# Will this change to a Trainium2 kernel pass its check?

The kernel runs 3 model parts in a row (ditl, mixerb, mamba370) on the 8 cores of one Trainium2 chip. It is written with Tile and Bass and kept as a source tree under src/, which a build step joins into one file. The check builds it, runs it in the instruction-level simulator with the race detector on, and compares the outputs with a reference. The source before the change passes.

## The change

~~~diff
--- a/src/ditl/norm2.py
+++ b/src/ditl/norm2.py
@@ -7,6 +7,7 @@
 def emit(k, c, half, bs, bt):
     t, p = k.t, k.pe
     g = lambda n: getattr(t, n + str(half))
+    k.dve.wait_ge(*c.rows_norm)
     ownernorm.scaled(k, c, g("x1")[:], g("nrs")[:], t.mrows[:, SCALE2, :], t.mrows[:, SHIFT2, :], g("h2c")[:], g("h2n")[:], bs)
     p.wait_ge(k.DVE, c.dve)
     p.wait_ge(*c.bank[bt])
--- a/src/ditl/oproj.py
+++ b/src/ditl/oproj.py
@@ -22,8 +22,8 @@
     v.tensor_tensor(getattr(t, f"xb{half}")[:], f32(k, bank, 256), t.mrows[:, GATE1_BIAS, :], ALU.add).then_inc(k.DVE, 1)
     c.dve += 1
     c.bank[bank] = (k.DVE, c.dve)
-def emit(k, c, half, bt, bo):
-    t, p, v, p0, a0, d0 = k.t, k.pe, k.dve, c.pe, c.act, c.dve
+def emit(k, c, half, bt, bo, between=None):
+    t, p, v, p0, a0 = k.t, k.pe, k.dve, c.pe, c.act
     g = lambda n: getattr(t, n + str(half))
     p.wait_ge(*c.bank[bt])
     for i in range(2):
@@ -33,6 +33,11 @@
         p.transpose(bf16(k, bt)[:, i * 128:i * 128 + 128], g("mixR")[:, i, :], t.id[:]).then_inc(k.PE, 1)
         k.act.wait_ge(k.PE, p0 + 1 + i)
         k.act.copy(g("mixT")[:, :, 16 * i:16 * i + 16], bf16(k, bt)[:, i * 128:i * 128 + 128].rearrange("p (r a) -> p r a", a=16)).then_inc(k.ACT, 1)
+    c.pe, c.act = p0 + 2, a0 + 2
+    c.bank[bt] = (k.ACT, a0 + 2)
+    if between:
+        between(k, c)
+    d0 = c.dve
     wait(k, p, cfg.L_WO)
     p.wait_ge(k.ACT, a0 + 2)
     p.wait_ge(*c.bank[bo])
@@ -40,11 +45,12 @@
         for q in range(4):
             mm = p.matmul(k.banks[32 * q:32 * q + 32, bo, :256], lhsT=g("mixT")[:, r, :], rhs=t.wo[:, r, q * 256:q * 256 + 256], start=r == 0, stop=r == 7)
     mm.then_inc(k.PE, 1)
-    v.wait_ge(k.PE, p0 + 3)
+    c.pe += 1
+    v.wait_ge(k.PE, c.pe)
     v.tensor_tensor(g("x1")[:], f32(k, bo, 256), t.mrows[:, GATE1, :], ALU.mult).then_inc(k.DVE, 1)
     v.wait_ge(k.DVE, d0 + 1)
     v.scalar_tensor_tensor(g("x1")[:], g("x1")[:], 1.0, g("xb")[:], ALU.mult, ALU.add, accum_out=g("nss")[:, 0:1]).then_inc(k.DVE, 1)
-    c.pe, c.act, c.dve = p0 + 3, a0 + 2, d0 + 2
+    c.dve = d0 + 2
     ownernorm.squares(k, c, g("x1")[:], g("nss"), g("nsq")[:])
-    c.bank[bt], c.bank[bo] = (k.ACT, a0 + 2), (k.DVE, d0 + 1)
+    c.bank[bo] = (k.DVE, d0 + 1)
 
--- a/src/main.py
+++ b/src/main.py
@@ -13,11 +13,11 @@
     spec |= {"mamba370_w_z": cols, "mamba370_dt_bias": vec, "mamba370_a_log": vec, "mamba370_skip": vec,
              "mamba370_w_dt": cols, "mamba370_g_o": vec, "mamba370_w_o": rows}
     return spec
-def store(nc, dst, full):
+def store(nc, dst, full, last=None):
     dst = dst.rearrange("(i p) (q c) -> p q i c", p=128, c=256)
     src = full[:].rearrange("p (q i) c -> p q i c", i=2)
-    for i in range(2):
-        nc.sync.dma_start(out=dst[:, :, i, :], in_=src[:, :, i, :])
+    for i, queue in enumerate((nc.sync, last or nc.sync)):
+        queue.dma_start(out=dst[:, :, i, :], in_=src[:, :, i, :])
 def tile_stack_ditl_mixerb_mamba370_kernel(tc, ins, outs):
     nc = tc.nc
     with arena.open_arena(nc, schedule.REGIONS) as (t, banks):
@@ -29,5 +29,5 @@
         store(nc, outs[0][256:512, :], t.y0f1)
         store(nc, outs[0][0:256, :], t.y0f0)
         store(nc, outs[1], t.y1f)
-        store(nc, outs[2], t.y2f)
+        store(nc, outs[2], t.y2f, nc.scalar)
 
--- a/src/schedule.py
+++ b/src/schedule.py
@@ -105,22 +105,25 @@
     own = c.pe
     mod.gathered(k, c)
     qkv.queries(k, c)
-    mod.along_rows(k, c, mod.GATE1, 2)
-    rows1 = (k.ACT, c.act)
-    oproj.prepare(k, c, 1, 3, own, rows1)
-    mod.along_rows(k, c, mod.SCALE2, 5)
-    oproj.emit(k, c, 1, 5, 3)
-    warm.spin(k, c, 2, 1)
+    warm.spin(k, c, 3, 1)
+    def first_gate(k, c):
+        mod.along_rows(k, c, mod.GATE1, 2)
+        c.rows1 = (k.ACT, c.act)
+        oproj.prepare(k, c, 1, 3, own, c.rows1)
+    oproj.emit(k, c, 1, 5, 4, first_gate)
+    mod.along_rows(k, c, mod.SCALE2, 6)
+    c.rows_norm = (k.ACT, c.act)
+    warm.spin(k, c, 1, 1)
     norm2.statistics(k, c, 1, 2)
     norm2.emit(k, c, 1, 2, 5)
     attention.prepare(k, c, 0)
     oproj.own_rows(k, c, 0, 5)
-    oproj.prepare(k, c, 0, 5, c.pe, rows1)
+    oproj.prepare(k, c, 0, 5, c.pe, c.rows1)
     mod.along_rows(k, c, mod.GATE2, 6)
     c.rows2 = (k.ACT, c.act)
     finish.prepare(k, c, 1)
     attention.transposes(k, c)
-    warm.spin(k, c, 6, 5)
+    warm.spin(k, c, 3, 5)
     mlp.up(k, c, 1, (2, 3))
     hid = c.hid
     attention.results(k, c, 0)
@@ -203,6 +206,8 @@
     conv.silu(k, c, t.sT[:, put, :], 0, conv.BANK[put])
     conv.silu(k, c, t.sT[:, get, :], 1, conv.BANK[get])
     ready = c.dve
+    gate.tanh(k, c, 0)
+    gate.silu(k, c, 0)
     decay.fades(k, c, 0, 5)
     decay.spread(k, c, 6)
     conv.taps(k, c, v0)
@@ -223,10 +228,8 @@
     decay.fades(k, c, 1, 6)
     link.link(k, c, 0)
     link.values(k, c, 2)
-    gate.tanh(k, c, 0)
     gate.tanh(k, c, 1)
     link.link(k, c, 1)
-    gate.silu(k, c, 0)
     gate.silu(k, c, 1)
     mix.mix(k, c, 0, 3)
     mix.mix(k, c, 1, 4)
~~~

## Review

The diff moves the gate-one rows inside oproj.emit through a callback, changes banks 3 to 4 and 5 to 6, and moves gate.tanh and gate.silu earlier. From the hunk header at line 105 of src/schedule.py: what stands before and after the moved calls, and which banks do neighbouring calls use?

~~~text
$ cat -n src/schedule.py | sed -n '75,154p'
75	    norm1.stats(k, c, 3)
76	    mod.product(k, c, t.wmA, 2, dcfg.L_WMA, 4)
77	    at = c.pe
78	    mod.columns(k, c, dcfg.L_WMA, t.vrowA2[:], t.vcolA[:, 8:10], 5)
79	    k.dve.wait_ge(k.DVE, c.dve)
80	    mod.send(k, c, t.mineA, t.mA, t.vcolA[:, dcfg.BMA:dcfg.BMA + 2], 4, at, "modA")
81	    warm.spin(k, c, 2, 7)
82	    norm1.scale(k, c, 2, g + 1, None)
83	    norm1.scale(k, c, 3, g + 2, k.act)
84	    norm1.copy_on_dve(k, c, 2)
85	    mod.columns(k, c, dcfg.L_VB, t.vrowB[:], t.vcolB[:, 0:22], 5)
86	    c.vcolB = c.dve
87	    warm.spin(k, c, 2, 7)
88	    norm1.modulate(k, c)
89	    qkv.keys_and_queries(k, c)
90	    qkv.values(k, c, (0,))
91	    attention.scores(k, c, 1)
92	    qkv.values(k, c, (1, 2, 3))
93	    attention.weigh(k, c, 1, second_modulation, qkv.copy_values)
94	def second_modulation(k, c):
95	    t = k.t
96	    mod.product(k, c, t.wmB, 4, dcfg.L_WMB, 0)
97	    c.mod_read = c.pe
98	    mod.columns(k, c, dcfg.L_WMB, t.vrowB2[:], t.vcolB[:, 22:26], 1)
99	    k.dve.wait_ge(k.DVE, c.dve)
100	    mod.send(k, c, t.mineB, t.mB, t.vcolB[:, dcfg.BMB:dcfg.BMB + 4], 0, c.mod_read, "modB")
101	def ditl_back(k, c):
102	    bfold.constants(k, c)
103	    warm.spin(k, c, 2, 5)
104	    oproj.own_rows(k, c, 1, 3)
105	    own = c.pe
106	    mod.gathered(k, c)
107	    qkv.queries(k, c)
108	    mod.along_rows(k, c, mod.GATE1, 2)
109	    rows1 = (k.ACT, c.act)
110	    oproj.prepare(k, c, 1, 3, own, rows1)
111	    mod.along_rows(k, c, mod.SCALE2, 5)
112	    oproj.emit(k, c, 1, 5, 3)
113	    warm.spin(k, c, 2, 1)
114	    norm2.statistics(k, c, 1, 2)
115	    norm2.emit(k, c, 1, 2, 5)
116	    attention.prepare(k, c, 0)
117	    oproj.own_rows(k, c, 0, 5)
118	    oproj.prepare(k, c, 0, 5, c.pe, rows1)
119	    mod.along_rows(k, c, mod.GATE2, 6)
120	    c.rows2 = (k.ACT, c.act)
121	    finish.prepare(k, c, 1)
122	    attention.transposes(k, c)
123	    warm.spin(k, c, 6, 5)
124	    mlp.up(k, c, 1, (2, 3))
125	    hid = c.hid
126	    attention.results(k, c, 0)
127	    mlp.down(k, c, 1, 0, hid, (0, 1))
128	    mlp.down(k, c, 1, 1, hid, (4, 5))
129	    mfold.columns(k, c, 6)
130	    mfold.token_rows(k, c, 0, 2)
131	    oproj.emit(k, c, 0, 7, 6)
132	    finish.emit(k, c, 1, 1)
133	    finish.send(k, c, 1)
134	def mixer(k, c):
135	    t = k.t
136	    x, sums, full, arrival = t.y01[:96, :], t.yss1[:96, :], t.y0f1, k.X.y01
137	    for b in mcfg.BLOCKS:
138	        half0 = c.squared
139	        token_norm.emit(k, c, b, x, sums, 3)
140	        if b == 0:
141	            c.squared = half0
142	            norm2.statistics(k, c, 0, 2)
143	            norm2.emit(k, c, 0, 2, 7)
144	            finish.prepare(k, c, 0)
145	            mfold.bias(k, c, 0, 5)
146	            mfold.gain(k, c, 0)
147	            warm.spin(k, c, 3, 0)
148	        else:
149	            mlp.down(k, c, 0, 0, c.hid0, (2, 3))
150	            mfold.bias(k, c, 1, 5)
151	            mfold.gain(k, c, 1)
152	            bfold.vectors(k, c, 4)
153	            bfold.diagonals(k, c)
154	            bfold.weights(k, c)
~~~

Those lines show oproj.own_rows in bank 3, the old order of GATE1 rows in bank 2 and SCALE2 rows in bank 5, and norm2.emit called for both halves, lines 115 and 143. The changed calls rest on mod.along_rows and on mrows: which lines across src/ define, write and read mrows, and where do the along_rows and spin definitions sit?

~~~text
$ grep -rnE 'mrows|def along_rows|along_rows\(|def spin|rows_norm|rows1|SCALE2|SHIFT2' src
src/ditl/config.py:6:GATE1, SHIFT2, SCALE2, GATE2 = 0, 8, 16, 24
src/ditl/norm2.py:3:from src.ditl.modulation import SCALE2, SHIFT2
src/ditl/norm2.py:10:    ownernorm.scaled(k, c, g("x1")[:], g("nrs")[:], t.mrows[:, SCALE2, :], t.mrows[:, SHIFT2, :], g("h2c")[:], g("h2n")[:], bs)
src/ditl/plan.py:13:    ("mcols", [128, 6, 8], F32), ("mhl", [128, 2, 6, 8], BF16), ("mrows", [128, 6, 256], F32), ("pick", [128, 48], BF16),
src/ditl/finish.py:8:    v.tensor_tensor(getattr(t, f"xb2{half}")[:], getattr(t, f"x1{half}")[:], t.mrows[:, GATE2_BIAS, :], ALU.add).then_inc(k.DVE, 1)
src/ditl/finish.py:15:    v.tensor_tensor(g("x2")[:], f32(k, bank, 256), t.mrows[:, GATE2, :], ALU.mult).then_inc(k.DVE, 1)
src/ditl/modulation.py:48:GATE1, GATE1_BIAS, SCALE2, SHIFT2, GATE2, GATE2_BIAS = range(6)
src/ditl/modulation.py:57:    v.tensor_scalar(t.mcols[:, SCALE2, :], at(cfg.SCALE2), 1.0, None, ALU.add).then_inc(k.DVE, 1)
src/ditl/modulation.py:58:    v.tensor_copy(t.mcols[:, SHIFT2, :], at(cfg.SHIFT2)).then_inc(k.DVE, 1)
src/ditl/modulation.py:66:def along_rows(k, c, first, bank):
src/ditl/modulation.py:80:    k.act.copy(t.mrows[:, first:first + 2, :].rearrange("p n c -> p (n c)"), f32(k, bank)).then_inc(k.ACT, 1)
src/ditl/oproj.py:22:    v.tensor_tensor(getattr(t, f"xb{half}")[:], f32(k, bank, 256), t.mrows[:, GATE1_BIAS, :], ALU.add).then_inc(k.DVE, 1)
src/ditl/oproj.py:44:    v.tensor_tensor(g("x1")[:], f32(k, bo, 256), t.mrows[:, GATE1, :], ALU.mult).then_inc(k.DVE, 1)
src/schedule.py:108:    mod.along_rows(k, c, mod.GATE1, 2)
src/schedule.py:109:    rows1 = (k.ACT, c.act)
src/schedule.py:110:    oproj.prepare(k, c, 1, 3, own, rows1)
src/schedule.py:111:    mod.along_rows(k, c, mod.SCALE2, 5)
src/schedule.py:118:    oproj.prepare(k, c, 0, 5, c.pe, rows1)
src/schedule.py:119:    mod.along_rows(k, c, mod.GATE2, 6)
src/common/warm.py:2:def spin(k, c, n, bank):
~~~

The grep showed mrows written at line 80 of src/ditl/modulation.py by k.act.copy and read at finish.py 8 and 15, norm2.py 10, oproj.py 22 and 44. From along_rows at line 66: which waits and increments stand in it, does it need c.pe and c.act, and which bank state does it leave?

~~~text
$ cat -n src/ditl/modulation.py | sed -n '24,84p'
24	    wait(k, k.pe, load)
25	    k.pe.wait_ge(*c.bank[bank])
26	    k.pe.transpose(bf16(k, bank, n), src, k.t.id[:n, :n]).then_inc(k.PE, 1)
27	    k.dve.wait_ge(k.PE, c.pe + 1)
28	    k.dve.tensor_copy(dst, bf16(k, bank, n)).then_inc(k.DVE, 1)
29	    c.pe, c.dve = c.pe + 1, c.dve + 1
30	    c.bank[bank] = (k.DVE, c.dve)
31	def product(k, c, w, n, load, bank):
32	    wait(k, k.pe, load)
33	    k.pe.wait_ge(k.DVE, c.sc)
34	    k.pe.wait_ge(*c.bank[bank])
35	    for m in range(n):
36	        for kk in range(8):
37	            mm = k.pe.matmul(f32(k, bank)[:, m:m + 1], lhsT=w[:, kk, m * 128:m * 128 + 128], rhs=k.t.sc[:, kk:kk + 1], start=kk == 0, stop=kk == 7)
38	    mm.then_inc(k.PE, 1)
39	    c.pe += 1
40	def send(k, c, mine, every, bias, bank, at, name):
41	    n = mine.shape[1]
42	    k.dve.wait_ge(k.PE, at)
43	    k.dve.tensor_tensor(mine[:], f32(k, bank, n), bias, ALU.add).then_inc(k.DVE, 1)
44	    c.dve += 1
45	    c.bank[bank] = (k.DVE, c.dve)
46	    k.pool.wait_ge(k.DVE, c.dve)
47	    exchange.gather_slots(k, c, every[:], mine[:], name)
48	GATE1, GATE1_BIAS, SCALE2, SHIFT2, GATE2, GATE2_BIAS = range(6)
49	def gathered(k, c):
50	    t, v, d0 = k.t, k.dve, c.dve
51	    mB = t.mB[:].rearrange("p r n -> p (r n)")
52	    at = lambda j: mB[:, j:j + 8]
53	    v.wait_ge(k.X.modB, exchange.ARRIVED)
54	    v.wait_ge(k.DVE, c.vcolB)
55	    v.tensor_copy(t.mcols[:, GATE1, :], at(cfg.GATE1)).then_inc(k.DVE, 1)
56	    v.tensor_tensor(t.mcols[:, GATE1_BIAS, :], at(cfg.GATE1), t.vcolB[:, cfg.BO:cfg.BO + 8], ALU.mult).then_inc(k.DVE, 1)
57	    v.tensor_scalar(t.mcols[:, SCALE2, :], at(cfg.SCALE2), 1.0, None, ALU.add).then_inc(k.DVE, 1)
58	    v.tensor_copy(t.mcols[:, SHIFT2, :], at(cfg.SHIFT2)).then_inc(k.DVE, 1)
59	    v.tensor_copy(t.mcols[:, GATE2, :], at(cfg.GATE2)).then_inc(k.DVE, 1)
60	    v.tensor_tensor(t.mcols[:, GATE2_BIAS, :], at(cfg.GATE2), t.vcolB[:, cfg.BDN:cfg.BDN + 8], ALU.mult).then_inc(k.DVE, 1)
61	    v.wait_ge(k.DVE, d0 + 6)
62	    v.tensor_copy(t.mhl[:, 0], t.mcols[:]).then_inc(k.DVE, 1)
63	    v.wait_ge(k.DVE, d0 + 7)
64	    v.tensor_tensor(t.mhl[:, 1], t.mcols[:], t.mhl[:, 0], ALU.subtract).then_inc(k.DVE, 1)
65	    c.dve = c.mcols = d0 + 8
66	def along_rows(k, c, first, bank):
67	    t = k.t
68	    k.pe.wait_ge(k.DVE, c.mcols)
69	    k.pe.wait_ge(*c.bank[bank])
70	    for n in range(2):
71	        for f in range(2):
72	            at = n * 256 + f * 128
73	            for term in range(2):
74	                for q in range(4):
75	                    col = t.mhl[:, term, first + n, 2 * q + f:2 * q + f + 1]
76	                    mm = k.pe.matmul(k.banks[32 * q:32 * q + 32, bank, at:at + 128], lhsT=col.to_broadcast([128, 32]), rhs=t.id[:], start=term == 0, stop=term == 1)
77	    mm.then_inc(k.PE, 1)
78	    c.pe += 1
79	    k.act.wait_ge(k.PE, c.pe)
80	    k.act.copy(t.mrows[:, first:first + 2, :].rearrange("p n c -> p (n c)"), f32(k, bank)).then_inc(k.ACT, 1)
81	    c.act += 1
82	    c.bank[bank] = (k.ACT, c.act)
~~~

Lines 66-82 of src/ditl/modulation.py take one PE and one ACT increment, wait for bank state, and leave the bank at the ACT count. From the changed file src/ditl/oproj.py: how do own_rows, prepare and emit use banks and counts, and can the callback's PE counts shift the later waits?

~~~text
$ cat -n src/ditl/oproj.py | sed -n '1,52p'
1	from src.common import exchange, ownernorm
2	from src.common.kit import ALU, bf16, f32
3	from src.common.stream import wait
4	from src.ditl import config as cfg
5	from src.ditl.modulation import GATE1, GATE1_BIAS
6	def own_rows(k, c, half, bank):
7	    t, p = k.t, k.pe
8	    wait(k, p, cfg.L_PICK)
9	    p.wait_ge(k.DVE, c.blank)
10	    p.wait_ge(*c.bank[bank])
11	    for n in cfg.L_X:
12	        wait(k, p, n)
13	    for i in range(2):
14	        for q in range(4):
15	            mm = p.matmul(k.banks[32 * q:32 * q + 32, bank, :256], lhsT=t.pick[:, 16 - 16 * i:48 - 16 * i], rhs=t.x[:, 2 * half + i, q * 256:q * 256 + 256], start=i == 0, stop=i == 1)
16	    mm.then_inc(k.PE, 1)
17	    c.pe += 1
18	def prepare(k, c, half, bank, at, rows):
19	    t, v = k.t, k.dve
20	    v.wait_ge(k.PE, at)
21	    v.wait_ge(*rows)
22	    v.tensor_tensor(getattr(t, f"xb{half}")[:], f32(k, bank, 256), t.mrows[:, GATE1_BIAS, :], ALU.add).then_inc(k.DVE, 1)
23	    c.dve += 1
24	    c.bank[bank] = (k.DVE, c.dve)
25	def emit(k, c, half, bt, bo):
26	    t, p, v, p0, a0, d0 = k.t, k.pe, k.dve, c.pe, c.act, c.dve
27	    g = lambda n: getattr(t, n + str(half))
28	    p.wait_ge(*c.bank[bt])
29	    for i in range(2):
30	        p.wait_ge(getattr(k.X, f"mix{half}{'ab'[i]}"), exchange.ARRIVED)
31	        if i == 1:
32	            p.wait_ge(k.ACT, a0 + 1)
33	        p.transpose(bf16(k, bt)[:, i * 128:i * 128 + 128], g("mixR")[:, i, :], t.id[:]).then_inc(k.PE, 1)
34	        k.act.wait_ge(k.PE, p0 + 1 + i)
35	        k.act.copy(g("mixT")[:, :, 16 * i:16 * i + 16], bf16(k, bt)[:, i * 128:i * 128 + 128].rearrange("p (r a) -> p r a", a=16)).then_inc(k.ACT, 1)
36	    wait(k, p, cfg.L_WO)
37	    p.wait_ge(k.ACT, a0 + 2)
38	    p.wait_ge(*c.bank[bo])
39	    for r in range(8):
40	        for q in range(4):
41	            mm = p.matmul(k.banks[32 * q:32 * q + 32, bo, :256], lhsT=g("mixT")[:, r, :], rhs=t.wo[:, r, q * 256:q * 256 + 256], start=r == 0, stop=r == 7)
42	    mm.then_inc(k.PE, 1)
43	    v.wait_ge(k.PE, p0 + 3)
44	    v.tensor_tensor(g("x1")[:], f32(k, bo, 256), t.mrows[:, GATE1, :], ALU.mult).then_inc(k.DVE, 1)
45	    v.wait_ge(k.DVE, d0 + 1)
46	    v.scalar_tensor_tensor(g("x1")[:], g("x1")[:], 1.0, g("xb")[:], ALU.mult, ALU.add, accum_out=g("nss")[:, 0:1]).then_inc(k.DVE, 1)
47	    c.pe, c.act, c.dve = p0 + 3, a0 + 2, d0 + 2
48	    ownernorm.squares(k, c, g("x1")[:], g("nss"), g("nsq")[:])
49	    c.bank[bt], c.bank[bo] = (k.ACT, a0 + 2), (k.DVE, d0 + 1)
~~~

Lines 6-49 of src/ditl/oproj.py, before the change, show own_rows leaving c.bank unset, prepare waiting on rows and emit taking d0 at line 26; the diff takes d0 after the callback, so xb and PE counts follow c. From the last hunk in src/schedule.py: where do gate.tanh and gate.silu now stand, and what uses ready, v0 and the banks around them?

~~~text
$ cat -n src/schedule.py | sed -n '155,234p'
155	        token_mix.emit(k, c, b, full, arrival)
156	        warm.spin(k, c, 7, 2)
157	        channel_norm.emit(k, c, b)
158	        warm.spin(k, c, 2, 2)
159	        channel_mlp.emit(k, c, b)
160	        if b == 0:
161	            mlp.up(k, c, 0, (4, 5))
162	            c.hid0 = c.hid
163	            mfold.token_rows(k, c, 1, 2)
164	        else:
165	            mlp.down(k, c, 0, 1, c.hid0, (4, 5))
166	        channel_mlp.owner(k, c, b, 3)
167	        x, sums = getattr(t, f"xn{b}")[:], getattr(t, f"xss{b}")[:]
168	        full, arrival = (t.xA, t.y1f)[b], getattr(k.X, f"xn{b}")
169	        if b == 0:
170	            channel_mlp.send(k, c, b, full)
171	    return x
172	def mamba(k, c, x):
173	    t = k.t
174	    c.projected, c.kept, c.tapped, c.tanh, c.gated, c.gz, c.spread, c.faded = ({} for _ in range(8))
175	    put, get, (v0, v1) = bcfg.PUT, bcfg.GET, bcfg.VAL
176	    rms.emit(k, c, x, t.xss1[:, 1:2], 3, 4)
177	    channel_mlp.send(k, c, 1, t.y1f)
178	    bout.residual(k, c, x)
179	    bfold.rates(k, c)
180	    finish.emit(k, c, 0, 6)
181	    finish.send(k, c, 0)
182	    warm.spin(k, c, 8, 1)
183	    decay.columns(k, c)
184	    conv.project(k, c, put)
185	    decay.rows(k, c)
186	    conv.project(k, c, get)
187	    conv.project(k, c, v0)
188	    conv.keep_on_act(k, c, put)
189	    decay.exponential(k, c)
190	    conv.keep_on_act(k, c, get)
191	    decay.softplus(k, c)
192	    conv.taps(k, c, put)
193	    conv.taps(k, c, get)
194	    conv.project(k, c, v1)
195	    gate.project(k, c, 0)
196	    decay.running(k, c)
197	    decay.spread(k, c, 5)
198	    decay.negative(k, c)
199	    conv.keep_on_dve(k, c, v0)
200	    conv.keep_on_dve(k, c, v1)
201	    conv.tanh(k, c, 0, conv.BANK[put], c.tapped[put])
202	    conv.tanh(k, c, 1, conv.BANK[get], c.tapped[get])
203	    conv.silu(k, c, t.sT[:, put, :], 0, conv.BANK[put])
204	    conv.silu(k, c, t.sT[:, get, :], 1, conv.BANK[get])
205	    ready = c.dve
206	    decay.fades(k, c, 0, 5)
207	    decay.spread(k, c, 6)
208	    conv.taps(k, c, v0)
209	    conv.taps(k, c, v1)
210	    decay.fades(k, c, 0, 6)
211	    link.product(k, c, 1, ready)
212	    link.quarter(k, c, 1)
213	    decay.mask_second(k, c, 5)
214	    conv.tanh(k, c, 2, conv.BANK[v0], c.tapped[v0])
215	    conv.tanh(k, c, 3, conv.BANK[v1], c.tapped[v1])
216	    conv.silu(k, c, t.sT[:, v0, :], 2, conv.BANK[v0])
217	    conv.silu(k, c, t.sT[:, v1, :], 3, conv.BANK[v1])
218	    ready = c.dve
219	    gate.project(k, c, 1)
220	    decay.fades(k, c, 1, 5)
221	    decay.mask_second(k, c, 6)
222	    link.transposes(k, c, 2, ready)
223	    decay.fades(k, c, 1, 6)
224	    link.link(k, c, 0)
225	    link.values(k, c, 2)
226	    gate.tanh(k, c, 0)
227	    gate.tanh(k, c, 1)
228	    link.link(k, c, 1)
229	    gate.silu(k, c, 0)
230	    gate.silu(k, c, 1)
231	    mix.mix(k, c, 0, 3)
232	    mix.mix(k, c, 1, 4)
233	    mix.gated(k, c, 0, 3, c.pe - 1)
234	    mix.gated(k, c, 1, 4, c.pe)
~~~

Lines 195-234 show gate.project(0) at 195 and gate.tanh and gate.silu of index 0 at 226 and 229; the diff moves both to after 205, ahead of decay.fades, link.product and the conv.tanh calls at 214 and 215. From these names: where are gate's tiles and its counts c.gz, c.tanh and c.gated written?

~~~text
$ grep -rnE 'c\.(gz|gated|tanh|tapped|faded|spread)\b|"(gz|tg|gate|thG|th|sz|zT|zs|tz|sg|gT)[A-Za-z0-9]*"|def (tanh|silu|project|scaled|squares|spin|open_arena|wait)\(|(at|SBUF|REGIONS) *= *' src
src/ditl/plan.py:11:    ("sg", [128, 8], F32), ("sc", [128, 8], BF16), ("mineA", [128, 2], F32), ("mA", [128, 8, 2], F32), ("mineB", [128, 4], F32), ("mB", [128, 8, 4], F32),
src/ditl/modulation.py:52:    at = lambda j: mB[:, j:j + 8]
src/ditl/modulation.py:72:            at = n * 256 + f * 128
src/mixerb/plan.py:8:WEIGHTS = of_block(0) + of_block(1) + [("vrowM", [40, 128], BF16), ("vcolM", [128, 40], F32), ("tgb", [96, 4, 256], BF16)]
src/mixerb/plan.py:11:    ("tsq", [96, 256], BF16), ("tmid", [96, 256], F32), ("th", [96, 256], BF16), ("hA", [128, 6, 256], BF16), ("xA", [128, 6, 256], BF16), ("tg", [128, 3, 768], BF16), ("x1b", [128, 2, 768], BF16),
src/mixerb/fold.py:13:        at = cfg.PER_BLOCK * b + cfg.BC
src/schedule.py:19:REGIONS = [RA, RL, RT, RO, RF, R0, R1, RM, R2, R3, RB]
src/schedule.py:21:            "th0", "th1", "c0a", "c0b", "c1a", "c1b", "xn0", "xn1", "xT", "ba", "bb", "y2"]
src/schedule.py:31:    k.at = stream.table([len(b) for b in static])
src/schedule.py:77:    at = c.pe
src/schedule.py:174:    c.projected, c.kept, c.tapped, c.tanh, c.gated, c.gz, c.spread, c.faded = ({} for _ in range(8))
src/schedule.py:201:    conv.tanh(k, c, 0, conv.BANK[put], c.tapped[put])
src/schedule.py:202:    conv.tanh(k, c, 1, conv.BANK[get], c.tapped[get])
src/schedule.py:214:    conv.tanh(k, c, 2, conv.BANK[v0], c.tapped[v0])
src/schedule.py:215:    conv.tanh(k, c, 3, conv.BANK[v1], c.tapped[v1])
src/common/warm.py:2:def spin(k, c, n, bank):
src/common/arena.py:23:def open_arena(nc, regions):
src/common/stream.py:18:def wait(k, engine, n):
src/common/ownernorm.py:2:def squares(k, c, x, sums, scratch):
src/common/ownernorm.py:23:def scaled(k, c, x, rs, gain, shift, mid, out, bank):
src/common/exchange.py:12:    send(k, c, out, src, name, repeat=SPREAD, sizes={"a": 16})
src/common/exchange.py:14:    send(k, c, out, src, name, repeat=SLOTS)
src/mamba370/mix.py:18:    k.dve.wait_ge(k.DVE, c.gz[pr])
src/mamba370/mix.py:25:def squares(k, c, bank):
src/mamba370/link.py:18:    k.dve.wait_ge(k.ACT, c.faded[i])
src/mamba370/link.py:29:            at = 256 * i + 128 * pr
src/mamba370/decay.py:83:    c.spread[b] = c.pe
src/mamba370/decay.py:86:    k.act.wait_ge(k.PE, c.spread[b])
src/mamba370/decay.py:89:        h, at = 2 * (b - 5) + m, 256 * m + 128 * i
src/mamba370/decay.py:92:    c.faded[i] = c.act
src/mamba370/decay.py:100:    c.spread[b] = c.pe
src/mamba370/gate.py:4:def project(k, c, pr):
src/mamba370/gate.py:10:    c.gated[pr] = c.pe
src/mamba370/gate.py:11:def tanh(k, c, pr):
src/mamba370/gate.py:12:    conv.tanh(k, c, 4 + pr, BANK[pr], c.gated[pr])
src/mamba370/gate.py:13:def silu(k, c, pr):
src/mamba370/gate.py:15:    c.gz[pr] = c.dve
src/mamba370/plan.py:9:FADES = [("D", [128, 4, 384], BF16), ("sg2", [128, 6, 256], F32), ("sT", [128, 4, 256], BF16), ("link", [128, 4, 384], BF16)]
src/mamba370/plan.py:15:    ("Gm", [128, 384], BF16), ("vdt", [128, 2, 4, 64], BF16), ("gz", [128, 2, 256], BF16),
src/mamba370/conv.py:5:def project(k, c, ch):
(48 lines in all)
~~~

That grep showed gate.tanh calling conv.tanh with index 4 plus pr, sg2 holding six slots, and gz as its own tile in src/mamba370/plan.py. Since norm2.emit gains k.dve.wait_ge(*c.rows_norm) before ownernorm.scaled: which engine reads the gain and shift rows, and which ACT count does statistics leave?

~~~text
$ cat -n src/common/ownernorm.py | sed -n '1,45p'
1	from src.common.kit import ACT, ALU, f32
2	def squares(k, c, x, sums, scratch):
3	    k.act.wait_ge(k.DVE, c.dve)
4	    k.act.activation(scratch, x, ACT.Square, accum_out=sums[:, 1:2]).then_inc(k.ACT, 1)
5	    k.pool.wait_ge(k.DVE, c.dve)
6	    k.pool.tensor_scalar(sums[:, 2:3], sums[:, 0:1], -1.0, None, ALU.mult).then_inc(k.POOL, 1)
7	    c.act, c.pool = c.act + 1, c.pool + 1
8	    c.squared = (c.act, c.pool)
9	def stats(k, c, sums, var, rs, fold, bank):
10	    n, p = sums.shape[0], k.pe
11	    ps = f32(k, bank, 3, n)
12	    p.wait_ge(*c.bank[bank])
13	    p.matmul(ps, lhsT=k.t.epsr[:, 0:n], rhs=k.t.epsr[:, 128:131], start=True, stop=False)
14	    p.wait_ge(k.ACT, c.squared[0])
15	    p.wait_ge(k.POOL, c.squared[1])
16	    p.matmul(ps, lhsT=fold, rhs=sums, start=False, stop=True).then_inc(k.PE, 1)
17	    k.dve.wait_ge(k.PE, c.pe + 1)
18	    k.dve.tensor_scalar(var, ps[:, 2:3], ps[:, 0:1], ps[:, 1:2], ALU.mult, ALU.add).then_inc(k.DVE, 1)
19	    k.pool.wait_ge(k.DVE, c.dve + 1)
20	    k.pool.tensor_tensor(rs, var, k.t.mhalf[:n, 0:1], ALU.pow).then_inc(k.POOL, 1)
21	    c.dve, c.pe, c.pool = c.dve + 1, c.pe + 1, c.pool + 1
22	    c.rs[bank] = c.pool
23	def scaled(k, c, x, rs, gain, shift, mid, out, bank):
24	    v, d0, n = k.dve, c.dve, x.shape[0]
25	    v.scalar_tensor_tensor(mid, x, f32(k, bank, 1, n), gain, ALU.subtract, ALU.mult).then_inc(k.DVE, 1)
26	    v.wait_ge(k.DVE, d0 + 1)
27	    v.wait_ge(k.POOL, c.rs[bank])
28	    v.scalar_tensor_tensor(out, mid, rs, shift, ALU.mult, ALU.add).then_inc(k.DVE, 1)
29	    c.dve = d0 + 2
30	    c.bank[bank] = (k.DVE, d0 + 1)
~~~

Lines 23-28 of src/common/ownernorm.py read gain and shift on k.dve, behind the added rows_norm wait; squares leaves ACT and POOL counts. From REGIONS in src/schedule.py, line 19, and sg2 and gz in the plan: which arena regions hold FADES and gz, and what lies there earlier?

~~~text
$ cat -n src/schedule.py | sed -n '1,74p'
1	from src.common import exchange, setup, stream, warm
2	from src.common.arena import end_of
3	from src.common.exchange import ARRIVED, LEFT
4	from src.common.kit import ALU, start_counts
5	from src.ditl import attention, config as dcfg, finish, mlp, modulation as mod, norm1, norm2, oproj, plan as dplan, qkv
6	from src.mamba370 import config as bcfg, conv, decay, fold as bfold, gate, link, mix, out as bout, plan as bplan, rms
7	from src.mixerb import channel_mlp, channel_norm, config as mcfg, fold as mfold, plan as mplan, token_mix, token_norm
8	RA = (0, dplan.MODULATION)
9	RL = (0, bplan.LATE)
10	RT = (6144, mplan.ROWS)
11	RO = (end_of(RA), dplan.OUT)
12	RF = (RO[0], bplan.FADES)
13	R0 = (end_of(RO), setup.REGION + dplan.WEIGHTS + dplan.SMALL)
14	R1 = (end_of(R0), dplan.EARLY)
15	RM = (end_of(R0), mplan.ACTS)
16	R2 = (max(end_of(R1), end_of(RM)), dplan.of_half(1) + dplan.of_half(0))
17	R3 = (end_of(R2), dplan.RESULT + mplan.WEIGHTS + bplan.WEIGHTS)
18	RB = (R2[0], bplan.ACTS)
19	REGIONS = [RA, RL, RT, RO, RF, R0, R1, RM, R2, R3, RB]
20	ARRIVALS = ["first", "modA", "modB", "mix1a", "mix1b", "mix0a", "mix0b", "h21", "h20", "rs1a", "rs1b", "rs0a", "rs0b", "y01", "y00",
21	            "th0", "th1", "c0a", "c0b", "c1a", "c1b", "xn0", "xn1", "xT", "ba", "bb", "y2"]
22	GATES = ["modA", "mix1b", "h21"]
23	def all_loads(k, pid):
24	    block0, block1 = mcfg.loads(k)
25	    return dcfg.loads(k, pid) + block0 + block1[:2] + bcfg.loads(k, pid) + block1[2:]
26	def emit(k):
27	    c = start_counts(k)
28	    c.wcu, c.turned1 = [0, 0], [0] * 4
29	    t = k.t
30	    static = all_loads(k, 0)
31	    k.at = stream.table([len(b) for b in static])
32	    stream.issue(k, k.act, static, 0, dcfg.ON_ACT)
33	    stream.issue(k, k.sp, static, dcfg.ON_ACT, dcfg.L_WMA)
34	    pid = k.sp.partition_id()
35	    bundles = all_loads(k, pid)
36	    def load(first, last, behind):
37	        k.sp.wait_ge(getattr(k.L, behind), LEFT)
38	        stream.issue(k, k.sp, bundles, first, last)
39	    stream.issue(k, k.sp, bundles, dcfg.L_WMA, dcfg.L_WV)
40	    ditl_front(k, c)
41	    k.sp.wait_ge(k.DVE, c.ident)
42	    load(dcfg.L_WV, dcfg.L_WUP, "modA")
43	    load(dcfg.L_WUP, dcfg.END, "mix1b")
44	    ditl_back(k, c)
45	    k.sp.wait_ge(k.PE, c.mod_read)
46	    load(mcfg.FIRST, mcfg.SECOND, "h21")
47	    x = mixer(k, c)
48	    k.sp.wait_ge(k.X.th0, ARRIVED)
49	    stream.issue(k, k.sp, bundles, mcfg.SECOND, len(bundles))
50	    mamba(k, c, x)
51	    e = k.pool
52	    for n in ("first", "y01", "y00", "xn1", "y2"):
53	        e.wait_ge(getattr(k.X, n), ARRIVED)
54	    e.wait_ge(k.sent, c.sent)
55	    e.wait_ge(k.DVE, c.dve)
56	    e.wait_ge(k.ACT, c.act)
57	    e.wait_ge(k.PE, c.pe)
58	    e.nop().then_inc(k.end, 1)
59	    stored = {"y0f1": "y01", "y0f0": "y00", "y1f": "xn1", "y2f": "y2"}
60	    done = {(getattr(k.X, x), ARRIVED): [getattr(t, n)[:]] for n, x in stored.items()}
61	    done[(k.end, 1)] = [getattr(t, n)[:] for n in vars(t) if n not in stored] + [k.banks[:]]
62	    return done
63	def ditl_front(k, c):
64	    t = k.t
65	    setup.first(k, c)
66	    exchange.gather_slots(k, c, t.heard[:2], t.mhalf[:2], "first")
67	    setup.rest(k, c)
68	    mod.silu_cond(k, c)
69	    norm1.stats_on_act(k, c, 0)
70	    norm1.stats(k, c, 1)
71	    g = c.pool
72	    norm1.stats(k, c, 2)
73	    norm1.scale(k, c, 0, g - 1, k.act, ALU.add)
74	    norm1.scale(k, c, 1, g, k.act)
~~~

Lines 8-19 of src/schedule.py lay RF (FADES) over RO (dplan.OUT) and RB (bplan.ACTS) over R2 (dplan.of_half), and lines 51-62 end with k.end and stored. From the plan names: which tiles and byte sizes lie in OUT, FADES, of_half and RESULT, so that sg2 slot 4 can be placed?

~~~text
$ grep -rnE '\], (F32|BF16)\)|^[A-Z]+ = .*(\[\(|of_block|of_half)|^def (of_half|of_block|end_of|size)' src
src/ditl/plan.py:2:MODULATION = [("wmA", [128, 8, 256], BF16), ("wmB", [128, 8, 512], BF16)]
src/ditl/plan.py:4:    ("wq", [128, 8, 128], BF16), ("wk", [128, 8, 128], BF16),
src/ditl/plan.py:5:    ("wv", [128, 8, 128], BF16), ("wup", [128, 8, 512], BF16), ("wdn", [128, 4, 1024], BF16),
src/ditl/plan.py:7:OUT = [("wo", [128, 8, 1024], BF16)]
src/ditl/plan.py:8:EARLY = [("x", [128, 4, 1024], BF16), ("xh", [128, 4, 1024], BF16), ("hT", [128, 8, 512], BF16)]
src/ditl/plan.py:10:    ("vrowA", [8, 128], BF16), ("vrowA2", [2, 128], BF16), ("vrowB", [22, 128], BF16), ("vrowB2", [4, 128], BF16), ("bv", [1, 128], BF16), ("vcolA", [128, 10], F32), ("vcolB", [128, 26], F32),
src/ditl/plan.py:11:    ("sg", [128, 8], F32), ("sc", [128, 8], BF16), ("mineA", [128, 2], F32), ("mA", [128, 8, 2], F32), ("mineB", [128, 4], F32), ("mB", [128, 8, 4], F32),
src/ditl/plan.py:12:    ("g1", [128, 8], F32), ("st", [128, 4, 2, 6], F32), ("mv", [128, 4, 2], F32), ("ve", [128, 4], F32), ("rs", [128, 4], F32),
src/ditl/plan.py:13:    ("mcols", [128, 6, 8], F32), ("mhl", [128, 2, 6, 8], BF16), ("mrows", [128, 6, 256], F32), ("pick", [128, 48], BF16),
src/ditl/plan.py:14:    ("bq8", [128, 1], F32), ("qT", [128, 512], BF16), ("kT", [128, 512], BF16), ("val", [128, 4, 128], BF16),
src/ditl/plan.py:15:    ("pr", [128, 4, 512], BF16), ("pT", [128, 2, 2, 4, 128], BF16),
src/ditl/plan.py:17:def of_half(h):
src/ditl/plan.py:19:        ("mx", [128, 4], F32), ("sm", [128, 4], F32), ("rc", [128, 4], F32), ("mix", [128, 2, 128], BF16), ("mixR", [128, 2, 128], BF16),
src/ditl/plan.py:20:        ("mixT", [128, 8, 32], BF16), ("xb", [128, 256], F32), ("x1", [128, 256], F32), ("xb2", [128, 256], F32), ("nss", [128, 3], F32), ("nsq", [128, 256], BF16),
src/ditl/plan.py:21:        ("nvar", [128, 1], F32), ("nrs", [128, 1], F32), ("h2c", [128, 256], F32), ("h2n", [128, 256], BF16), ("h2T", [128, 8, 32], BF16),
src/ditl/plan.py:22:        ("h2", [128, 8, 256], BF16), ("hid", [128, 4, 2, 128], BF16), ("part", [128, 2, 1024], BF16), ("recv", [128, 2, 1024], BF16),
src/ditl/plan.py:23:        ("x2", [128, 256], F32), ("y0", [128, 256], BF16), ("yss", [128, 3], F32))]
src/ditl/plan.py:24:RESULT = [("y0f1", [128, 8, 256], BF16), ("y0f0", [128, 8, 256], BF16)]
src/mixerb/plan.py:2:def of_block(b):
src/mixerb/plan.py:4:        ("wtu", [128, 2, 384], BF16), ("wtd", [128, 3, 256], BF16), ("wcu", [128, 6, 384], BF16), ("wcd", [128, 3, 768], BF16),
src/mixerb/plan.py:5:        ("bcd", [1, 768], BF16), ("bcb", [128, 6], BF16), ("bupf", [128, 3], F32),
src/mixerb/plan.py:6:        ("tvar", [96, 1], F32), ("trs", [96, 1], F32), ("cst", [128, 2, 3, 6], F32),
src/mixerb/plan.py:7:        ("cmv", [128, 2, 2], F32), ("cve", [128, 2], F32), ("crs", [128, 2], F32), ("xn", [96, 256], BF16), ("xss", [96, 3], F32))]
src/mixerb/plan.py:8:WEIGHTS = of_block(0) + of_block(1) + [("vrowM", [40, 128], BF16), ("vcolM", [128, 40], F32), ("tgb", [96, 4, 256], BF16)]
src/mixerb/plan.py:9:ROWS = [("trow", [1, 4, 768], BF16)]
src/mixerb/plan.py:11:    ("tsq", [96, 256], BF16), ("tmid", [96, 256], F32), ("th", [96, 256], BF16), ("hA", [128, 6, 256], BF16), ("xA", [128, 6, 256], BF16), ("tg", [128, 3, 768], BF16), ("x1b", [128, 2, 768], BF16),
src/mixerb/plan.py:12:    ("cxh", [128, 2, 768], BF16), ("chT", [128, 6, 2, 128], BF16), ("chid", [128, 2, 3, 128], BF16), ("cpart", [128, 2, 768], BF16), ("crecv", [128, 2, 768], BF16),
src/mixerb/plan.py:13:    ("y1f", [128, 6, 256], BF16),
src/common/arena.py:12:def end_of(region):
src/common/arena.py:24:    with nc.sbuf_tensor("arena", [128, LIMIT - ORIGIN - 64], mybir.dt.uint8) as _, nc.psum_tensor("banks", [128, 8, 512], F32) as banks:
src/common/setup.py:3:    ("one", [128, 128], F32), ("id32", [128, 128], F32), ("id", [128, 128], BF16), 
src/common/setup.py:4:    ("ones", [128, 128], BF16), ("sel", [128, 48], BF16), ("fold32", [128, 32], F32),
src/common/setup.py:5:    ("blk3", [128, 3, 32], F32), ("blk4", [128, 4, 32], F32), ("blkr", [128, 3, 32], F32), ("mhalf", [128, 4], F32),
src/common/setup.py:6:    ("zero", [128, 128], F32), ("mask32", [128, 128], F32), ("mask", [128, 128], BF16), ("junk", [128, 4], F32), ("heard", [128, 8, 4], F32), ("epsr", [1, 132], F32),
src/mamba370/plan.py:4:    ("vrowS", [26, 128], BF16), ("vcolS", [128, 26], F32), ("wb", [128, 8, WIDTH], BF16),
src/mamba370/plan.py:5:    ("hb", [128, 3, 4], BF16), ("hbf", [128, 2, 4], F32), ("na", [128, 4], F32), ("skf", [128, 2], F32), ("dsk", [128, 2, 128], BF16),
src/mamba370/plan.py:6:    ("tri", [128, 256], BF16), ("uT", [128, 4, 260], BF16),
src/mamba370/plan.py:8:LATE = [("wo2", [128, 2, 1024], BF16), ("diag", [128, 4, 4, 128], BF16)]
src/mamba370/plan.py:9:FADES = [("D", [128, 4, 384], BF16), ("sg2", [128, 6, 256], F32), ("sT", [128, 4, 256], BF16), ("link", [128, 4, 384], BF16)]
src/mamba370/plan.py:10:ARRIVING = [("xT", [128, 8, 192], BF16), ("brecv", [128, 2, 1026], BF16), ("y2f", [128, 8, 256], BF16)]
(46 lines in all)
~~~

The sizes put sg2 inside wo's 16384 bytes (FADES is 3072 plus 6144 plus 2048 plus 3072), so slot 4 overlays wo; gz's offset was not shown, as the result was cut. From conv.tanh, conv.silu and the mamba370 plan: where does gz lie in ACTS, and which waits name sg2, gz and BANK?

~~~text
$ grep -rnE '\], (BF16|F32)\)|ACTS|sg2|gz|c\.tanh|def (tanh|silu|project)|BANK|c\.tapped|c\.gated' src/mamba370
src/mamba370/mix.py:18:    k.dve.wait_ge(k.DVE, c.gz[pr])
src/mamba370/mix.py:19:    k.dve.tensor_tensor(t.yT[:, pr, :], f32(k, bank, 256), t.gz[:, pr, :], ALU.mult).then_inc(k.DVE, 1)
src/mamba370/gate.py:3:BANK = (7, 0)
src/mamba370/gate.py:4:def project(k, c, pr):
src/mamba370/gate.py:5:    k.pe.wait_ge(*c.bank[BANK[pr]])
src/mamba370/gate.py:7:        mm = rms.matmul(k, f32(k, BANK[pr], 256), cfg.ZCOL + 128 * pr, kk)
src/mamba370/gate.py:10:    c.gated[pr] = c.pe
src/mamba370/gate.py:11:def tanh(k, c, pr):
src/mamba370/gate.py:12:    conv.tanh(k, c, 4 + pr, BANK[pr], c.gated[pr])
src/mamba370/gate.py:13:def silu(k, c, pr):
src/mamba370/gate.py:14:    conv.silu(k, c, k.t.gz[:, pr, :], 4 + pr, BANK[pr])
src/mamba370/gate.py:15:    c.gz[pr] = c.dve
src/mamba370/plan.py:4:    ("vrowS", [26, 128], BF16), ("vcolS", [128, 26], F32), ("wb", [128, 8, WIDTH], BF16),
src/mamba370/plan.py:5:    ("hb", [128, 3, 4], BF16), ("hbf", [128, 2, 4], F32), ("na", [128, 4], F32), ("skf", [128, 2], F32), ("dsk", [128, 2, 128], BF16),
src/mamba370/plan.py:6:    ("tri", [128, 256], BF16), ("uT", [128, 4, 260], BF16),
src/mamba370/plan.py:8:LATE = [("wo2", [128, 2, 1024], BF16), ("diag", [128, 4, 4, 128], BF16)]
src/mamba370/plan.py:9:FADES = [("D", [128, 4, 384], BF16), ("sg2", [128, 6, 256], F32), ("sT", [128, 4, 256], BF16), ("link", [128, 4, 384], BF16)]
src/mamba370/plan.py:10:ARRIVING = [("xT", [128, 8, 192], BF16), ("brecv", [128, 2, 1026], BF16), ("y2f", [128, 8, 256], BF16)]
src/mamba370/plan.py:11:ACTS = ARRIVING + [
src/mamba370/plan.py:12:    ("ysq1", [96, 256], BF16), ("yms", [96, 1], F32), ("yrs", [96, 1], F32), ("yxh", [96, 256], BF16), ("yxs", [128, 192], BF16),
src/mamba370/plan.py:13:    ("dT", [4, 256], F32), ("dz", [128, 2, 4], F32), ("da", [128, 2, 4], F32), ("dt", [128, 2, 4], F32), ("dth", [128, 2, 4], F32), ("aa", [128, 2, 4], F32),
src/mamba370/plan.py:14:    ("ahi", [128, 2, 4], BF16), ("alo", [128, 2, 4], BF16), ("nrun", [128, 2, 4], F32), 
src/mamba370/plan.py:15:    ("Gm", [128, 384], BF16), ("vdt", [128, 2, 4, 64], BF16), ("gz", [128, 2, 256], BF16),
src/mamba370/plan.py:16:    ("yT", [128, 2, 256], BF16), ("ysq", [128, 2, 256], BF16), ("bpart", [128, 2, 1026], BF16), ("yr", [128, 256], BF16),
src/mamba370/plan.py:17:    ("bs2", [128, 4], F32), ("bro", [128, 1], F32), ("y2", [128, 256], BF16),
src/mamba370/conv.py:4:BANK = {ch: 1 + n for n, ch in enumerate(ORDER)}
src/mamba370/conv.py:5:def project(k, c, ch):
src/mamba370/conv.py:6:    b = BANK[ch]
src/mamba370/conv.py:16:    k.act.copy(k.t.uT[:, ch, 3:259], f32(k, BANK[ch], 256)).then_inc(k.ACT, 1)
src/mamba370/conv.py:22:    k.dve.tensor_copy(k.t.uT[:, ch, 3:259], f32(k, BANK[ch], 256)).then_inc(k.DVE, 1)
src/mamba370/conv.py:26:    b = BANK[ch]
src/mamba370/conv.py:33:    c.tapped[ch] = c.pe
src/mamba370/conv.py:34:def tanh(k, c, slot, bank, at):
src/mamba370/conv.py:36:    k.act.activation(k.t.sg2[:, slot, :], f32(k, bank, 256), ACT.Tanh, scale=0.5).then_inc(k.ACT, 1)
src/mamba370/conv.py:38:    c.tanh[slot] = c.act
src/mamba370/conv.py:39:def silu(k, c, out, slot, bank):
src/mamba370/conv.py:40:    k.dve.wait_ge(k.ACT, c.tanh[slot])
src/mamba370/conv.py:41:    k.dve.scalar_tensor_tensor(out, k.t.sg2[:, slot, :], 1.0, f32(k, bank, 256), ALU.add, ALU.mult).then_inc(k.DVE, 1)
~~~

Terms 11272, 1416, 1184, 64, 768 and 1024 sum to 15728, so gz lies inside part1 (13380 to 17476) if unpadded; gate's tanh waits c.gated and silu waits c.tanh, in bank 7. From the bank arguments 1, 4 and 6 of the schedule hunk: what uses PSUM banks in src/ditl, and with which release?

~~~text
$ grep -rnE 'c\.bank\[[^b]|f32\(k, [^b]|bf16\(k, [^b]|banks\[|BANK|range\(n\)' src/ditl
src/ditl/norm1.py:37:    k.pe.wait_ge(*c.bank[n])
src/ditl/norm1.py:39:        mm = k.pe.transpose(bf16(k, n)[:, kk * 128:kk * 128 + 128], t.xh[:, tt, kk * 128:kk * 128 + 128], t.id[:])
src/ditl/norm1.py:45:        k.act.copy(turned(k, n), bf16(k, n).rearrange("p (k t) -> p k t", k=8)).then_inc(k.ACT, 1)
src/ditl/norm1.py:47:        c.bank[n] = (k.ACT, c.act)
src/ditl/norm1.py:52:    k.dve.tensor_copy(turned(k, n), bf16(k, n).rearrange("p (k t) -> p k t", k=8)).then_inc(k.DVE, 1)
src/ditl/norm1.py:54:    c.bank[n] = (k.DVE, c.dve)
src/ditl/mlp.py:11:        b = banks[m % 2]
src/ditl/mlp.py:21:    c.bank[banks[0]], c.bank[banks[1]] = (k.ACT, a0 + 3), (k.ACT, a0 + 4)
src/ditl/mlp.py:35:    k.act.copy(g("part")[:, i, 0:512], f32(k, banks[0])).then_inc(k.ACT, 1)
src/ditl/mlp.py:37:    k.dve.tensor_copy(g("part")[:, i, 512:1024], f32(k, banks[1])).then_inc(k.DVE, 1)
src/ditl/mlp.py:39:    c.bank[banks[0]], c.bank[banks[1]] = (k.ACT, c.act), (k.DVE, c.dve)
src/ditl/attention.py:5:T_BANK = (4, 7)
src/ditl/attention.py:13:        p.wait_ge(*c.bank[u])
src/ditl/attention.py:14:        p.matmul(f32(k, u), lhsT=t.qT[hs, q0:q0 + 128], rhs=t.kT[hs, :], start=True, stop=True).then_inc(k.PE, 1)
src/ditl/attention.py:23:        v.tensor_reduce(mx[:, u:u + 1], f32(k, u), AX.X, ALU.max, negate=True).then_inc(k.DVE, 1)
src/ditl/attention.py:26:        k.act.activation(pr[:, u, :], f32(k, u), ACT.Exp, bias=mx[:, u:u + 1], accum_out=sm[:, u:u + 1]).then_inc(k.ACT, 1)
src/ditl/attention.py:29:        p.wait_ge(*(c.bank[T_BANK[u]] if u < 2 else (k.DVE, d0 + C_AT[u - 2])))
src/ditl/attention.py:31:            mm = p.transpose(bf16(k, T_BANK[u % 2])[:, kt * 128:kt * 128 + 128], pr[:, u, kt * 128:kt * 128 + 128], t.id[:])
src/ditl/attention.py:37:        v.tensor_copy(pT[:, 0, u % 2].rearrange("p t c -> p (t c)"), bf16(k, T_BANK[u % 2], 512)).then_inc(k.DVE, 1)
src/ditl/attention.py:41:            p.wait_ge(*c.bank[6])
src/ditl/attention.py:47:            mm = p.matmul(f32(k, 6)[:, u * 64:u * 64 + 64], lhsT=pT[:, 0, u % 2, kt, :], rhs=t.val[:, kt, hs], start=kt == 0, stop=kt == 3)
src/ditl/attention.py:55:        v.tensor_tensor(mix[:, i, :].rearrange("p (h e) -> p h e", h=2), f32(k, 6)[:, i * 128:i * 128 + 128].rearrange("p (h e) -> p h e", h=2),
src/ditl/attention.py:66:    c.bank[0:4] = [(k.ACT, a0 + 1 + u) for u in range(4)]
src/ditl/attention.py:71:    c.bank[4], c.bank[7], c.bank[6] = (k.DVE, d0 + C_AT[2]), (k.DVE, d0 + C_AT[3]), (k.DVE, d0 + 14)
src/ditl/attention.py:79:        v.tensor_reduce(mx[:, u:u + 1], f32(k, u), AX.X, ALU.max, negate=True).then_inc(k.DVE, 1)
src/ditl/attention.py:81:        k.act.activation(t.pr[:, u, :], f32(k, u), ACT.Exp, bias=mx[:, u:u + 1], accum_out=sm[:, u:u + 1]).then_inc(k.ACT, 1)
src/ditl/attention.py:82:        c.bank[u] = (k.ACT, a0 + 1 + u)
src/ditl/attention.py:88:        p.wait_ge(*c.bank[T_BANK[b]])
src/ditl/attention.py:92:                mm = p.transpose(bf16(k, T_BANK[b])[:, (u % 2) * 512 + kt * 128:(u % 2) * 512 + kt * 128 + 128], k.t.pr[:, u, kt * 128:kt * 128 + 128], k.t.id[:])
src/ditl/attention.py:101:        v.tensor_copy(t.pT[:, i].rearrange("p u t c -> p (u t c)"), bf16(k, T_BANK[i])).then_inc(k.DVE, 1)
src/ditl/attention.py:103:        c.bank[T_BANK[i]] = (k.DVE, d0 + 2 * i + 1)
src/ditl/attention.py:104:    p.wait_ge(*c.bank[6])
src/ditl/attention.py:110:                mm = p.matmul(f32(k, 6)[:, i * 128 + u * 64:i * 128 + u * 64 + 64], lhsT=t.pT[:, i, u, kt, :], rhs=t.val[:, kt, hs], start=kt == 0, stop=kt == 3)
src/ditl/attention.py:115:        v.tensor_tensor(g("mix")[:, i, :].rearrange("p (h e) -> p h e", h=2), f32(k, 6)[:, i * 128:i * 128 + 128].rearrange("p (h e) -> p h e", h=2),
src/ditl/attention.py:120:    c.bank[6] = (k.DVE, c.dve)
src/ditl/qkv.py:9:    k.dve.tensor_scalar(t.qT[:, half * 256:half * 256 + 256], f32(k, Q, 256), t.vcolB[:, cfg.BQ:cfg.BQ + 1], 0.125, ALU.add, ALU.mult).then_inc(k.DVE, 1)
src/ditl/qkv.py:13:    c.bank[Q] = (k.DVE, c.qT)
src/ditl/qkv.py:16:    p.wait_ge(*c.bank[K])
src/ditl/qkv.py:17:    p.wait_ge(*c.bank[Q])
src/ditl/qkv.py:22:        mk = p.matmul(f32(k, K), lhsT=t.wk[:, kk, :], rhs=t.hT[:, kk, :], start=kk == 0, stop=kk == 7)
(58 lines in all)
~~~

Attention lines 71, 103 and 120 set c.bank[4] and c.bank[6] at DVE counts; emit waits on c.bank[4] and along_rows on c.bank[6], each as last set before the call; warm.spin's bank wait and Q were not shown. From the store hunk and the moved spin: what does spin wait on in bank 1, which banks are Q and K, and what orders y2f before the nc.scalar store?

~~~text
$ grep -rnE 'wait_ge\(\*c\.bank\[bank\]\)|range\(n\)|^(Q|K|Q, K|K, Q)\b.*=|\bnc\.(sync|scalar|gpsimd)|\btc\.|y2f|done\b|emit\(k\)' src
src/ditl/qkv.py:4:K, V, Q = 4, 5, 6
src/ditl/modulation.py:25:    k.pe.wait_ge(*c.bank[bank])
src/ditl/modulation.py:34:    k.pe.wait_ge(*c.bank[bank])
src/ditl/modulation.py:35:    for m in range(n):
src/ditl/modulation.py:69:    k.pe.wait_ge(*c.bank[bank])
src/ditl/oproj.py:10:    p.wait_ge(*c.bank[bank])
src/main.py:20:        nc.sync.dma_start(out=dst[:, :, i, :], in_=src[:, :, i, :])
src/main.py:22:    nc = tc.nc
src/main.py:25:        k.ld, k.sent, k.end = stream.open_ring(k), tc.alloc_semaphore("sent"), tc.alloc_semaphore("end")
src/main.py:26:        done = {}
src/main.py:27:        with tc.tile_critical(name="layers", done=done):
src/main.py:28:            done.update(schedule.emit(k))
src/main.py:32:        store(nc, outs[2], t.y2f)
src/mixerb/fold.py:7:    k.pe.wait_ge(*c.bank[bank])
src/mixerb/fold.py:21:    p.wait_ge(*c.bank[bank])
src/mixerb/fold.py:36:    p.wait_ge(*c.bank[bank])
src/schedule.py:26:def emit(k):
src/schedule.py:59:    stored = {"y0f1": "y01", "y0f0": "y00", "y1f": "xn1", "y2f": "y2"}
src/schedule.py:60:    done = {(getattr(k.X, x), ARRIVED): [getattr(t, n)[:]] for n, x in stored.items()}
src/schedule.py:61:    done[(k.end, 1)] = [getattr(t, n)[:] for n in vars(t) if n not in stored] + [k.banks[:]]
src/schedule.py:62:    return done
src/common/ownersum.py:4:    p.wait_ge(*c.bank[bank])
src/common/warm.py:3:    k.pe.wait_ge(*c.bank[bank])
src/common/warm.py:5:    for _ in range(n):
src/common/kit.py:7:    nc = tc.nc
src/common/kit.py:8:    k = SimpleNamespace(tc=tc, nc=nc, ins=ins, t=t, banks=banks, pe=nc.tensor, act=nc.scalar, dve=nc.vector, pool=nc.gpsimd, sp=nc.sync)
src/common/kit.py:10:        setattr(k, n, tc.alloc_semaphore("count_" + n.lower()))
src/common/kit.py:11:    k.X = SimpleNamespace(**{n: tc.alloc_semaphore("x_" + n, fresh=True) for n in arrivals})
src/common/kit.py:12:    k.L = SimpleNamespace(**{n: tc.alloc_semaphore("l_" + n) for n in gates})
src/common/stream.py:3:    return [k.tc.alloc_semaphore(f"ld{i}") for i in range(RING)]
src/common/ownernorm.py:12:    p.wait_ge(*c.bank[bank])
src/mamba370/mix.py:5:    p.wait_ge(*c.bank[bank])
src/mamba370/mix.py:28:    p.wait_ge(*c.bank[bank])
src/mamba370/link.py:6:    k.pe.wait_ge(*c.bank[bank])
src/mamba370/link.py:26:    k.pe.wait_ge(*c.bank[bank])
src/mamba370/plan.py:10:ARRIVING = [("xT", [128, 8, 192], BF16), ("brecv", [128, 2, 1026], BF16), ("y2f", [128, 8, 256], BF16)]
src/mamba370/fold.py:14:    k.pe.wait_ge(*c.bank[bank])
src/mamba370/out.py:55:    exchange.spread_rows(k, c, t.y2f[:], t.y2[:], "y2")
~~~

Spin waits on c.bank (warm.py line 3), Q is bank 6 and K bank 4 (qkv.py line 4), and y2f is named in done with X.y2 (schedule.py lines 59-60); Tile's placing of that wait on the ACT queue was not read. The lines read close mrows, the bank 4 reuse, the counts and the sg2 slot. Only likely closed are gz over part1 and bank 6 after qkv.queries. Does the changed kernel pass?

## Verdict

1. The change puts the GATE1 rows inside oproj.emit, SCALE2 rows after it (bank 6), the product in bank 4, gate.tanh and gate.silu of index 0 earlier, and one y2f store on nc.scalar.
2. mrows: squares formerly followed the SCALE2 copy on ACT, and norm2 waited through c.squared. Now k.dve waits on c.rows_norm; scaled reads gain and shift on DVE (ownernorm.py 25 and 28). Closed.
3. Counts: emit publishes c.pe and c.act before the callback and takes d0 after it. along_rows adds one PE and one ACT (modulation.py 78-82), so the PE wait and the xb wait remain exact. Closed.
4. Banks: emit waits on c.bank[4] (attention.py 71), spin on c.bank[1] (warm.py 3), along_rows on its own bank. Bank 6 is also Q; qkv.py 64 records its reader after qkv.queries. Likely closed.
5. Gate: tanh waits c.gated, silu waits c.tanh. PE has gate.project(0) ahead of decay.spread(5), so no new cycle. sg2 slot 4 lies over wo, whose bytes slots 0 and 1 already overlay. gz lies over part1, sent long before; the completion wait was not read, yet y01's arrival likely implies it.
6. Store: done ties y2f to X.y2 (schedule.py 59-60). Tile likely puts that wait on the ACT queue too; its code was not read, so this weighs most and stays open.
7. No line read shows a failure, so the kernel likely passes.

Forecast: passes.

## The check

~~~text
tile_stack_ditl_mixerb_mamba370.py: 37 modules, 1731 lines
Relative error of output 0 in the simulator: 2.307e-03
Relative error of output 1 in the simulator: 5.151e-03
Relative error of output 2 in the simulator: 6.833e-03
1 passed
~~~

## What the pass rests on

The kernel passed, with relative errors 2.307e-03, 5.151e-03 and 6.833e-03. The added wait on c.rows_norm in norm2.emit is the candidate, because squares now stands ahead of the SCALE2 copy on ACT. From that hunk: what stands in src/ditl/norm2.py, and does any other wait of statistics or emit reach that copy before DVE reads mrows?

~~~text
$ cat -n src/ditl/norm2.py | sed -n '1,30p'
1	from src.common import exchange, ownernorm
2	from src.common.kit import bf16
3	from src.ditl.modulation import SCALE2, SHIFT2
4	def statistics(k, c, half, bs):
5	    g = lambda n: getattr(k.t, n + str(half))
6	    ownernorm.stats(k, c, g("nss")[:], g("nvar")[:], g("nrs")[:], k.t.blk4[:].rearrange("p q b -> p (q b)"), bs)
7	def emit(k, c, half, bs, bt):
8	    t, p = k.t, k.pe
9	    g = lambda n: getattr(t, n + str(half))
10	    k.dve.wait_ge(*c.rows_norm)
11	    ownernorm.scaled(k, c, g("x1")[:], g("nrs")[:], t.mrows[:, SCALE2, :], t.mrows[:, SHIFT2, :], g("h2c")[:], g("h2n")[:], bs)
12	    p.wait_ge(k.DVE, c.dve)
13	    p.wait_ge(*c.bank[bt])
14	    for f in range(2):
15	        mm = p.transpose(bf16(k, bt)[:, f * 128:f * 128 + 128], g("h2n")[:, f * 128:f * 128 + 128], t.id[:])
16	    mm.then_inc(k.PE, 1)
17	    c.pe += 1
18	    k.act.wait_ge(k.PE, c.pe)
19	    k.act.copy(g("h2T")[:].rearrange("p (q f) s -> p f q s", f=2), bf16(k, bt, 256).rearrange("p (f q s) -> p f q s", f=2, q=4)).then_inc(k.ACT, 1)
20	    c.act += 1
21	    c.bank[bt] = (k.ACT, c.act)
22	    k.pool.wait_ge(k.ACT, c.act)
23	    exchange.gather_slots(k, c, g("h2")[:], g("h2T")[:].rearrange("p j s -> p (j s)"), f"h2{half}")
~~~

The removal of the rows_norm wait would leave an ACT write and a DVE read of mrows with nothing between them, if no other wait covers them. Which lines of lib/ name RaceCondition and uninitialized, and do they tell which of the two reports would come first?

~~~text
$ grep -rnE 'RaceCondition|uninitialized|potentially conflicting' lib/concourse
(library or docs, not printed)
~~~

Lines 10-23 of src/ditl/norm2.py hold one DVE wait on ACT, the rows_norm wait; statistics waits on ACT through c.bank[2], left at the count of the GATE1 copy, and through c.squared, which counts the squares. The grep listed where RaceCondition and check_uninitialized_reads are named, but not which report comes first. Does the kernel fail once line 10 is taken away, and under which report?

The wait on c.rows_norm orders the ACT copy into the SCALE2 and SHIFT2 rows of mrows (modulation.py line 80) before their DVE reads (ownernorm.py lines 25 and 28). The copy now follows the squares on ACT, so the c.squared wait in statistics stops one ACT count short of it, and for half 1 no other wait that was read covers it. Without this wait DVE likely reads the rows while ACT writes them, or before, and the race detector should name mrows.

~~~diff
--- a/src/ditl/norm2.py
+++ b/src/ditl/norm2.py
@@ -7,7 +7,6 @@
 def emit(k, c, half, bs, bt):
     t, p = k.t, k.pe
     g = lambda n: getattr(t, n + str(half))
-    k.dve.wait_ge(*c.rows_norm)
     ownernorm.scaled(k, c, g("x1")[:], g("nrs")[:], t.mrows[:, SCALE2, :], t.mrows[:, SHIFT2, :], g("h2c")[:], g("h2n")[:], bs)
     p.wait_ge(k.DVE, c.dve)
     p.wait_ge(*c.bank[bt])
~~~

The check should fail in the run with a RaceCondition between the ACT copy and the DVE read of mrows in half 1; a read of uninitialized bytes of mrows is the less likely form.

~~~text
tile_stack_ditl_mixerb_mamba370.py: 37 modules, 1730 lines
E   concourse.bass_interp.WorkerRaceCondition: Worker process crashed during simulation: 1 (exit code 1), 2 (exit code 1), 3 (exit code 1), 4 (exit code 1), 5 (exit code 1), 8 (exit code 1)
E   Worker 1 raised bass_rust.RaceCondition: Single-core race (core 0)
E   READ(timed_kernel/mrows_145) without proper synchronization with prior op WRITE(timed_kernel/mrows_145) which is Activation instruction #21, but this READ is only synchronized with Activation instructions through #20.
E   Prior Instruction I-902 : ACT TensorCopy wait:S[count_pe]>=32 out=[dt.float32@timed_kernel/mrows_145_set+512:[[1536, 128], [1, 512]]] in=[dt.float32@banks_set+3072:[[4096, 128], [1, 512]]]  update:S[count_act]++1 layer=timed_kernel
E   Current Instruction I-915 : DVE TensorScalarPtr out=[dt.float32@timed_kernel/h2c1_182_set:[[256, 128], [1, 256]]] in=[dt.float32@timed_kernel/x11_176_set:[[256, 128], [1, 256]], dt.float32@banks_set+1024:[[4096, 128], [1, 1]], dt.float32@timed_kernel/mrows_145_set+512:[[1536, 128], [1, 256]]] op0=AluOpType.subtract reverse0=False op1=AluOpType.mult reverse1=False apply_transpose=False is_tensor_scalar_addr=False is_scalar_tensor_tensor=True is_tensor_tensor_scan=False negate_second_output=False  update:S[count_dve]++1 layer=timed_kernel
E   Prior WRITE AP: PhysicalAccessPattern(ap=[[1536, 128], [1, 512]], offset=512, dtype=dt.float32, dynamic_ap_info=None, memref='timed_kernel/mrows_145', memsetref='timed_kernel/mrows_145_set', shape_register=None, bass_ap=None)
E   Current READ AP: PhysicalAccessPattern(ap=[[1536, 128], [1, 256]], offset=512, dtype=dt.float32, dynamic_ap_info=None, memref='timed_kernel/mrows_145', memsetref='timed_kernel/mrows_145_set', shape_register=None, bass_ap=None)
E   Shadow view of prior WRITE:697
E   Shadow view of current READ:699
E   Prior Instruction Traceback:
E     File "test_sim_stack_ditl_mixerb_mamba370.py", line 1161, in test_tile_stack_ditl_mixerb_mamba370
E       _rtest()
E     File "test_sim_stack_ditl_mixerb_mamba370.py", line 867, in test_tile_stack_ditl_mixerb_mamba370
E       _ret = tile_stack_ditl_mixerb_mamba370_kernel(tc, ins, outs)
E     File "src/main.py:28, in tile_stack_ditl_mixerb_mamba370_kernel
E       done.update(schedule__emit(k))
E     File "src/schedule.py:44, in schedule__emit
E       schedule__ditl_back(k, c)
E     File "src/schedule.py:114, in schedule__ditl_back
E       ditl_modulation__along_rows(k, c, ditl_modulation__SCALE2, 6)
E     File "src/ditl/modulation.py:80, in ditl_modulation__along_rows
E       k.act.copy(t.mrows[:, first:first + 2, :].rearrange("p n c -> p (n c)"), common_kit__f32(k, bank)).then_inc(k.ACT, 1)
E   Current Instruction Traceback:
E     File "test_sim_stack_ditl_mixerb_mamba370.py", line 1161, in test_tile_stack_ditl_mixerb_mamba370
E       _rtest()
E     File "test_sim_stack_ditl_mixerb_mamba370.py", line 867, in test_tile_stack_ditl_mixerb_mamba370
E       _ret = tile_stack_ditl_mixerb_mamba370_kernel(tc, ins, outs)
E     File "src/main.py:28, in tile_stack_ditl_mixerb_mamba370_kernel
E       done.update(schedule__emit(k))
E     File "src/schedule.py:44, in schedule__emit
E       schedule__ditl_back(k, c)
E     File "src/schedule.py:118, in schedule__ditl_back
E       ditl_norm2__emit(k, c, 1, 2, 5)
E     File "src/ditl/norm2.py:10, in ditl_norm2__emit
E       common_ownernorm__scaled(k, c, g("x1")[:], g("nrs")[:], t.mrows[:, ditl_modulation__SCALE2, :], t.mrows[:, ditl_modulation__SHIFT2, :], g("h2c")[:], g("h2n")[:], bs)
E     File "src/common/ownernorm.py:25, in common_ownernorm__scaled
E       v.scalar_tensor_tensor(mid, x, common_kit__f32(k, bank, 1, n), gain, common_kit__ALU.subtract, common_kit__ALU.mult).then_inc(k.DVE, 1)
E   caused by RuntimeError: in instruction I-915: OpDebugInfo(OpDebugInfoData { op_name: None, tensorizer_id: None, filename: Some("tile_stack_ditl_mixerb_mamba370.py"), lineno: Some(556), bass_funcname: Some("common_ownernorm__scaled"), kernel_name: Some("test_tile_stack_ditl_mixerb_mamba370:timed_kernel"), 
E   (The other workers' errors are in this exception's `raised`, and on stderr.)
1 failed
~~~

## Why

In the changed kernel, oproj.emit issues the half 1 squares on ACT before along_rows copies the SCALE2 and SHIFT2 rows into mrows, so the c.squared wait in ownernorm.stats stops one ACT count short of that copy. The wait on c.rows_norm in src/ditl/norm2.py reaches the copy's count before DVE reads the rows in ownernorm.scaled. With that line removed, the race detector raised a RaceCondition on mrows: the copy was Activation instruction #21, the DVE read synchronized only through #20. The runs do not isolate the bank changes, the earlier gate calls or the y2f store on nc.scalar. Here the DVE read of the SCALE2 rows held where the ACT count waited for, directly or through PE, included their copy, and failed where it stopped at the squares before that copy.

Read before the verdict: src/schedule.py:75-154, src/ditl/modulation.py:24-84, src/ditl/oproj.py:1-52, src/schedule.py:155-234, src/common/ownernorm.py:1-45, src/schedule.py:1-74.
